# Will this change to a Trainium2 kernel pass its check?

The kernel runs 3 model parts in a row (pe, gru, lumina) on the 8 cores of one Trainium2 chip. It is written with Tile and Bass and kept as a source tree under src/, which a build step joins into one file. The check builds it, runs it in the instruction-level simulator with the race detector on, and compares the outputs with a reference. The source before the change passes.

## The change

~~~diff
--- a/src/common/banks.py
+++ b/src/common/banks.py
@@ -17,8 +17,9 @@
     ("up", (0, 1, 2, 3, 6, 7, 4, 5), "up", "up", ("mod",)),
     ("down", (0, 1, 2, 3), "down", "down", ()),
     ("rows0", (4, 7), "gru_out", "gru_out", ()),
-    ("gate_a", (0, 1), "gru", "gru", ()),
-    ("gate_b", (2, 3), "gru", "gru", ()),
+    ("gate_rx", (0, 1), "gru", "gru", ()),
+    ("gate_z", (2, 3), "gru", "gru", ()),
+    ("gate_h", (4,), "gru", "gru", ()),
     ("state", (5, 6), "down", "gru", ()),
     ("warm_gru", (7,), "gru", "gru", ()),
     ("rows1_late", (0, 1), "gru_out", "gru_out", ()),
--- a/src/gru/layer.py
+++ b/src/gru/layer.py
@@ -1,7 +1,6 @@
 from src.common import banks, tables
 from src.common.lines import Batch
 from src.gru import load, output, state, steps
-from src.gru.config import KC
 def prefetch(k):
     up = k.up_done
     for items, mark in ((load.input_weights(k), up[0]), (load.recurrent_weights(k), up[3]), (load.output_weights(k), up[5])):
@@ -15,17 +14,15 @@
     return batch
 class Entry:
     def __init__(self, k, small):
-        self.k, self.g, self.small, self.spread = k, steps.Steps(), small, None
+        self.k, self.g, self.small, self.blank = k, steps.Steps(), small, state.blank(k)
     def chunk(self, c, mark):
         if c == 0:
-            steps.first_state(self.k, self.g, self.small)
-        if c < KC:
-            self.spread = state.spread_input(self.k, c, mark)
+            state.first(self.k, self.g, self.small, self.blank)
         self.last = mark
 def run(k, entry, between=()):
     sb, g = k.sb, entry.g
-    steps.run(k, g, entry.spread, entry.last, between)
+    steps.run(k, g, entry.last, between)
     tables.use(k, tables.ATTENTION)
-    late = output.rows(k, g, 4, 2, banks.of("rows1_late")[0], [(k.dve, g.mul_n[5])], sb.g_y1[:, 1])
+    late = output.rows(k, g, 4, 2, banks.of("rows1_late")[0], [(k.dve, g.added[5])], sb.g_y1[:, 1])
     return g, late, lambda: output.rows(k, g, 0, 4, banks.of("rows1_early")[0], [(k.act, k.act.n)], sb.g_y1[:, 0])
 
--- a/src/gru/output.py
+++ b/src/gru/output.py
@@ -1,20 +1,24 @@
 from src.common.names import P
 from src.gru.config import FIRST_BLOCK, KC, SEQ
+def trail(sb, c, pair):
+    at = 64 * pair + 48
+    return sb.g_hT[:, c].rearrange("p s b -> p (s b)")[:, at : at + 32]
 def rows(k, g, first, steps, bank, free, out):
     nc, sb = k.nc, k.sb
     n, x0 = steps * SEQ, SEQ * (FIRST_BLOCK + first)
     ps = sb.bank(bank, 2)[0:n]
     for line, mark in free:
         k.pe.after(line, mark)
-    k.pe.after(k.dve, g.compact[first + steps - 1])
+    k.pe.after(k.act, g.heads[first + steps])
+    k.pe.after(k.dve, g.tails[first + steps])
     for i in range(8):
         k.stream.wait(k.pe, f"g_w_o{i}")
     marks = []
     for at, width in ((0, 512), (512, 256)):
         cols = slice(at, at + width)
         for c in range(KC):
-            lhs = sb.g_hC[:, c, first : first + steps].rearrange("p s b -> p (s b)")
-            nc.tensor.matmul(ps[:, cols], lhsT=lhs, rhs=sb.g_w_o[:, c, cols], start=(c == 0), stop=False)
+            for i in range(steps // 2):
+                nc.tensor.matmul(ps[32 * i : 32 * i + 32, cols], lhsT=trail(sb, c, first // 2 + i), rhs=sb.g_w_o[:, c, cols], start=(c == 0), stop=False)
         for c in range(at // P, (at + width) // P):
             nc.tensor.matmul(ps[:, c * P : (c + 1) * P], lhsT=sb.pe_y0[:, c, x0 : x0 + n], rhs=sb.k_ident[:, :], start=False, stop=False)
         inst = nc.tensor.matmul(ps[:, cols], lhsT=sb.k_ones[0:1, 0:n], rhs=sb.g_b_o[:, cols], start=False, stop=True)
--- a/src/gru/plan.py
+++ b/src/gru/plan.py
@@ -1,24 +1,25 @@
 from src.common.names import BF, F32, P
-from src.pe.plan import A0
+from src.pe.plan import A0, W_DN
 W0 = 4096
 G0 = A0 + 29184 + 10240
 ROWS = (
     ("g_w_in", W0, (P, 6, 2304), BF, "down", "gru"),
     ("g_w_back", W0 + 27648, (P, 6, 2304), BF, "down", "gru"),
     ("g_w_o", W0 + 55296, (P, 6, 768), BF, "down", "l_wo"),
-    ("g_h", G0, (P, 2, 192), F32, "down", "gru"),
+    ("g_h", G0, (P, 192), F32, "down", "gru"),
+    ("g_hs", G0 + 768, (P, 192), F32, "gru", "gru"),
     ("g_hb", G0 + 1536, (P, 192), BF, "down", "gru"),
-    ("g_hT", G0 + 1920, (P, 6, 7, 32), BF, "down", "gru_out"),
-    ("g_xT", G0 + 4608, (P, 6, 6, 32), BF, "down", "gru_out"),
+    ("g_hT", G0 + 1920, (P, 6, 7, 32), BF, "down", "l_wo"),
+    ("g_zh", G0 + 4608, (P, 192), F32, "gru", "gru"),
+    ("g_nu", G0 + 5376, (P, 192), F32, "gru", "gru"),
+    ("g_zhb", G0 + 6144, (P, 192), BF, "gru", "gru"),
+    ("g_nub", G0 + 6528, (P, 192), BF, "gru", "gru"),
     ("g_b_in", G0 + 6912, (1, 2304), BF, "down", "gru"),
     ("g_b_o", G0 + 11520, (1, 768), BF, "down", "l_wo"),
     ("g_r", A0 + 25856, (P, 192), F32, "gru", "gru"),
     ("g_z", A0 + 26624, (P, 192), F32, "gru", "gru"),
-    ("g_xn", A0 + 34688, (P, 2, 192), F32, "gru", "gru"),
-    ("g_u", A0 + 28160, (P, 192), F32, "gru", "gru"),
-    ("g_t", A0 + 28928, (P, 192), F32, "gru", "gru"),
-    ("g_n", A0 + 29696, (P, 192), F32, "gru", "gru"),
-    ("g_hC", A0 + 33536, (P, 6, 6, 16), BF, "gru", "l_wo"),
-    ("g_y1", A0 + 30464, (P, 2, 768), BF, "gru", "l_wo"),
+    ("g_n", A0 + 27392, (P, 192), F32, "gru", "gru"),
+    ("g_t", A0 + 28160, (P, 192), F32, "gru", "gru"),
+    ("g_y1", W_DN + 16384, (P, 2, 768), BF, "gru", "l_wo"),
 )
 
--- a/src/gru/state.py
+++ b/src/gru/state.py
@@ -1,29 +1,46 @@
 from src.common import banks
-from src.common.names import P
-from src.gru.config import EACH, FIRST_BLOCK, SEQ, STEPS
+from src.common.names import ALU, P
+from src.gru.config import EACH, GROUPS, SEQ
 BANK_A, BANK_B = banks.of("state")
-def spread_input(k, c, mark):
-    sb = k.sb
-    src = sb.pe_y0[:, c, SEQ * FIRST_BLOCK : SEQ * (FIRST_BLOCK + STEPS)].rearrange("p (s b) -> p s b", b=SEQ)
-    dst = sb.g_xT[:, c].rearrange("p s (two b) -> p s two b", two=2)
-    k.dve.after(k.dve, mark)
-    return k.dve.mark(k.nc.vector.tensor_copy(dst, src.unsqueeze(2).broadcast_to([P, STEPS, 2, SEQ])))
-def compact(k, g, s):
-    k.dve.after(k.act, g.heads[s + 1])
-    k.dve.after(k.dve, g.tails[s + 1])
-    return k.dve.mark(k.nc.vector.tensor_copy(k.sb.g_hC[:, :, s], k.sb.g_hT[:, :, s + 1, 0:SEQ]))
-def turn(k, s, ready):
+SWAP = [(i + 16) % 32 for i in range(32)]
+def columns(matrix, parity, groups=slice(0, GROUPS)):
+    return matrix.rearrange("p (j two b) -> p j two b", j=GROUPS, two=2)[:, groups, parity]
+def turn_part(k, part, matrix, parity, first, last):
     nc, sb = k.nc, k.sb
-    a, b = sb.bank_bf(BANK_A)[:, 0:P], sb.bank_bf(BANK_B)[:, 0:P]
-    for line, mark in ready:
-        k.pe.after(line, mark)
-    first = k.pe.mark(nc.tensor.transpose(a, sb.g_hb[:, 0:P], sb.k_ident[:, :]))
-    nc.tensor.transpose(b[0:64], sb.g_hb[:, P:EACH], sb.k_ident[:, :])
-    second = k.pe.mark(nc.tensor.transpose(b[64:128], sb.g_hb[:, P:EACH], sb.k_ident[:, :]))
-    k.act.after(k.pe, first)
-    head = k.act.mark(nc.scalar.copy(sb.g_hT[:, 0:4, s], a.rearrange("p (j b) -> p j b", b=32)))
-    tail = b.rearrange("p (pair odd b) -> p pair odd b", odd=2, b=32)
-    k.dve.after(k.pe, second)
-    nc.vector.tensor_copy(sb.g_hT[0:64, 4:6, s], tail[0:64, :, 0])
-    return second, head, k.dve.mark(nc.vector.tensor_copy(sb.g_hT[64:128, 4:6, s], tail[64:128, :, 1]))
+    flags = dict(start=first, stop=last, skip_group_check=True)
+    a, b = sb.bank(BANK_A)[:, 0 : GROUPS * SEQ], sb.bank(BANK_B)[:, 0 : 2 * SEQ]
+    head = k.pe.mark(nc.tensor.matmul(a, lhsT=part[:, 0:P], rhs=columns(matrix, parity), **flags))
+    for odd in range(2):
+        inst = nc.tensor.matmul(b[64 * odd : 64 * odd + 64], lhsT=part[:, P:EACH], rhs=columns(matrix, parity, slice(odd, GROUPS, 2)), **flags)
+    return head, k.pe.mark(inst)
+def keep_turned(k, g, s, marks):
+    nc, sb = k.nc, k.sb
+    at = SEQ * (s % 2)
+    dst = sb.g_hT[:, :, s, at : at + SEQ]
+    k.act.after(k.pe, marks[0])
+    g.heads[s] = k.act.mark(nc.scalar.copy(dst[:, 0:4], sb.bank(BANK_A)[:, 0 : GROUPS * SEQ].rearrange("p (j b) -> p j b", b=SEQ)))
+    k.dve.after(k.pe, marks[1])
+    g.tails[s] = k.dve.mark(nc.vector.tensor_copy(dst[:, 4:6], sb.bank(BANK_B)[:, 0 : 2 * SEQ].rearrange("p (c b) -> p c b", b=SEQ)))
+def first(k, g, small, blank):
+    small.done(k.dve)
+    small.done(k.pe)
+    g.state[-1] = k.dve.mark(k.nc.vector.tensor_copy(k.sb.g_h[:, :], k.sb.g_hb[:, :]))
+    k.act.after(k.pool, blank)
+    k.dve.after(k.pool, blank)
+    keep_turned(k, g, 0, turn_part(k, k.sb.g_hb, k.sb.k_ident, 0, True, True))
+def blank(k):
+    return k.pool.chain(k.nc.gpsimd.memset(k.sb.g_hT[:, :, :, :], 0.0))
+def turn(k, g, s, zh, new):
+    sb, parity = k.sb, (s - 1) % 2
+    k.pe.after(k.act, zh)
+    turn_part(k, sb.g_zhb, sb.k_ident, parity, True, False)
+    k.pe.after(k.dve, new)
+    keep_turned(k, g, s, turn_part(k, sb.g_nub, sb.k_minus[:, :], parity, False, True))
+def keep(k, g, s):
+    nc, sb = k.nc, k.sb
+    g.read[s] = k.dve.chain(minus_new(k, sb.g_nu[:, :]))
+    k.dve.chain(nc.vector.tensor_sub(sb.g_hs[:, :], sb.g_zh[:, :], sb.g_nu[:, :]))
+    g.state[s] = k.dve.mark(nc.vector.stream_shuffle(sb.g_h[:, :], sb.g_hs[:, :], SWAP))
+def minus_new(k, out):
+    return k.nc.vector.scalar_tensor_tensor(out=out, in0=k.sb.g_z[:, :], scalar=1.0, in1=k.sb.g_n[:, :], op0=ALU.subtract, op1=ALU.mult)
 
--- a/src/gru/steps.py
+++ b/src/gru/steps.py
@@ -2,103 +2,87 @@
 from src.common.names import ACT
 from src.common.warm import warm
 from src.gru import state
-from src.gru.config import EACH, GROUPS, KC, STEPS
-BANKS_A, BANKS_B, BANK_SPARE = banks.of("gate_a"), banks.of("gate_b"), banks.of("warm_gru")
-AHEAD = 3
-GATES = {"r": slice(0, 1), "z": slice(1, 2), "r n": slice(0, 3, 2), "z n": slice(1, 3)}
+from src.gru.config import EACH, FIRST_BLOCK, GROUPS, KC, SEQ, STEPS
+BANKS_RX, BANKS_Z, BANK_H, BANK_SPARE = banks.of("gate_rx"), banks.of("gate_z"), banks.of("gate_h"), banks.of("warm_gru")
+GATES = {"r": slice(0, 1), "z": slice(1, 2), "n": slice(2, 3), "r n": slice(0, 3, 2)}
+FILL = ((5, 1), (7, 1))
 class Steps:
     def __init__(self):
-        self.sig_z, self.mul_n, self.copied, self.turned, self.heads, self.tails = {}, {}, {}, {}, {}, {}
-        self.new, self.compact = {}, {}
-def products(k, lhs, w, gates, out, start, bias=None, chunks=range(KC)):
-    nc, cols = k.nc, GATES[gates]
+        self.heads, self.tails, self.state, self.read, self.added = {}, {}, {}, {}, {}
+def by_gate(k, lhs, rows, gates, out, start, stop):
+    cols = GATES[gates]
     n = EACH * len(range(3)[cols])
-    for c in chunks:
-        by_gate = w[:, c].rearrange("p (g n) -> p g n", g=3)
-        for j in range(GROUPS):
-            rhs = by_gate[:, cols, EACH * j : EACH * (j + 1)]
-            inst = nc.tensor.matmul(out[32 * j : 32 * j + 32, 0:n], lhsT=lhs[:, c], rhs=rhs, start=start and c == 0, stop=c == KC - 1, skip_group_check=True)
-    if bias is not None:
-        by_gate = bias.rearrange("p (g n) -> p g n", g=3)
-        for j in range(GROUPS):
-            rhs = by_gate[:, cols, EACH * j : EACH * (j + 1)]
-            inst = nc.tensor.matmul(out[32 * j : 32 * j + 32, 0:n], lhsT=k.sb.k_ones[0:1, 0:32], rhs=rhs, start=False, stop=True, skip_group_check=True)
+    gate = rows.rearrange("p (g n) -> p g n", g=3)
+    for j in range(GROUPS):
+        rhs = gate[:, cols, EACH * j : EACH * (j + 1)]
+        inst = k.nc.tensor.matmul(out[32 * j : 32 * j + 32, 0:n], lhsT=lhs, rhs=rhs, start=start, stop=stop, skip_group_check=True)
+    return inst
+def input_pieces(k, pair, gates, out):
+    sb, x0 = k.sb, SEQ * (FIRST_BLOCK + 2 * pair)
+    calls = [lambda c=c: by_gate(k, sb.pe_y0[:, c, x0 : x0 + 2 * SEQ], sb.g_w_in[:, c], gates, out, c == 0, False) for c in range(KC)]
+    return [*calls, lambda: by_gate(k, sb.k_ones[0:1, 0:32], sb.g_b_in[:, :], gates, out, False, True)]
+def pair_pieces(k, pair):
+    return [*input_pieces(k, pair, "r n", k.sb.bank(BANKS_RX[pair % 2])), *input_pieces(k, pair, "z", k.sb.bank(BANKS_Z[pair % 2]))]
+def of_state(k, s, gate, out, start):
+    for c in range(KC):
+        inst = by_gate(k, k.sb.g_hT[:, c, s], k.sb.g_w_back[:, c], gate, out, start and c == 0, c == KC - 1)
     return k.pe.mark(inst)
-def input_r(k, g, s, part):
-    sb = k.sb
-    k.pe.after(k.dve, g.mul_n.get(s - 2))
-    chunks, bias = (range(AHEAD), None) if part == 0 else (range(AHEAD, KC), sb.g_b_in[:, :])
-    products(k, sb.g_xT[:, :, s], sb.g_w_in, "r", sb.bank(BANKS_A[s % 2]), True, bias, chunks)
-def input_zn(k, g, s):
-    sb = k.sb
-    k.pe.after(k.act, g.sig_z.get(s - 2))
-    return products(k, sb.g_xT[:, :, s], sb.g_w_in, "z n", sb.bank(BANKS_B[s % 2]), True, sb.g_b_in[:, :])
-def keep_xn(k, g, s, mark):
-    sb = k.sb
-    k.act.after(k.pe, mark)
-    k.act.after(k.dve, g.new.get(s - 2))
-    g.copied[s] = k.act.mark(k.nc.scalar.copy(sb.g_xn[:, s % 2], sb.bank(BANKS_B[s % 2])[:, EACH : 2 * EACH]))
-def state_part(k, g, s):
-    sb, h = k.sb, k.sb.g_hT[:, :, s]
+def products(k, g, s):
+    sb, pair = k.sb, s // 2
+    rx, z, h = sb.bank(BANKS_RX[pair % 2]), sb.bank(BANKS_Z[pair % 2]), sb.bank(BANK_H)
     k.pe.after(k.act, g.heads[s])
     k.pe.after(k.dve, g.tails[s])
-    first = products(k, h, sb.g_w_back, "r n", sb.bank(BANKS_A[s % 2]), False)
-    k.pe.after(k.act, g.copied[s])
-    return first, products(k, h, sb.g_w_back, "z", sb.bank(BANKS_B[s % 2]), False)
+    pieces = pair_pieces(k, 0) if s == 0 else []
+    for call in pieces[: KC + 1]:
+        call()
+    for i in range(8):
+        k.stream.wait(k.pe, f"g_w_back{i}")
+    marks = [of_state(k, s, "r", rx, False), of_state(k, s, "n", h, s % 2 == 0)]
+    for call in pieces[KC + 1 :]:
+        call()
+    return [*marks, of_state(k, s, "z", z, False)]
 def gates(k, g, s, marks):
     nc, sb = k.nc, k.sb
-    a, b = sb.bank(BANKS_A[s % 2]), sb.bank(BANKS_B[s % 2])
-    old = sb.g_h[:, s % 2]
+    rx, z, h = sb.bank(BANKS_RX[s // 2 % 2]), sb.bank(BANKS_Z[s // 2 % 2]), sb.bank(BANK_H)
     k.act.after(k.pe, marks[0])
-    sig_r = k.act.mark(nc.scalar.activation(out=sb.g_r[:, :], in_=a[:, 0:EACH], func=ACT.Sigmoid))
-    k.act.after(k.pe, marks[1])
-    k.act.after(k.dve, g.new.get(s - 1))
-    g.sig_z[s] = k.act.mark(nc.scalar.activation(out=sb.g_z[:, :], in_=b[:, 0:EACH], func=ACT.Sigmoid))
+    sig_r = k.act.mark(nc.scalar.activation(out=sb.g_r[:, :], in_=rx[:, 0:EACH], func=ACT.Sigmoid))
     k.dve.after(k.act, sig_r)
-    g.mul_n[s] = k.dve.chain(nc.vector.tensor_mul(sb.g_t[:, :], sb.g_r[:, :], a[:, EACH : 2 * EACH]))
-    k.act.after(k.dve, k.dve.mark(nc.vector.tensor_add(sb.g_t[:, :], sb.g_t[:, :], sb.g_xn[:, s % 2])))
+    k.dve.after(k.pe, marks[1])
+    k.dve.chain(nc.vector.tensor_mul(sb.g_t[:, :], sb.g_r[:, :], h[:, 0:EACH]))
+    g.added[s] = k.dve.mark(nc.vector.tensor_add(sb.g_t[:, :], sb.g_t[:, :], rx[:, EACH : 2 * EACH]))
+    k.act.after(k.pe, marks[2])
+    k.act.after(k.dve, g.read.get(s - 1))
+    sig_z = k.act.mark(nc.scalar.activation(out=sb.g_z[:, :], in_=z[:, 0:EACH], func=ACT.Sigmoid))
+    k.act.after(k.dve, g.added[s])
     tanh = k.act.mark(nc.scalar.activation(out=sb.g_n[:, :], in_=sb.g_t[:, :], func=ACT.Tanh))
+    k.dve.after(k.act, sig_z)
+    k.dve.after(k.dve, g.state[s - 1])
+    k.act.after(k.dve, k.dve.mark(nc.vector.tensor_mul(sb.g_zh[:, :], sb.g_z[:, :], sb.g_h[:, :])))
+    zh = k.act.mark(nc.scalar.copy(sb.g_zhb[:, :], sb.g_zh[:, :]))
     k.dve.after(k.act, tanh)
-    k.dve.chain(nc.vector.tensor_sub(sb.g_u[:, :], old, sb.g_n[:, :]))
-    k.dve.after(k.act, g.sig_z[s])
-    k.dve.chain(nc.vector.tensor_mul(sb.g_u[:, :], sb.g_u[:, :], sb.g_z[:, :]))
-    k.dve.after(k.pe, g.turned[s])
-    return k.dve.mark(nc.vector.tensor_add(sb.g_hb[:, :], sb.g_n[:, :], sb.g_u[:, :]))
-def keep_state(k, g, s):
-    sb = k.sb
-    g.new[s] = k.dve.mark(k.nc.vector.tensor_add(sb.g_h[:, (s + 1) % 2], sb.g_n[:, :], sb.g_u[:, :]))
-    k.act.after(k.dve, g.new[s])
-    k.dve.after(k.dve, g.new[s])
-def first_state(k, g, small):
-    small.done(k.dve)
-    small.done(k.pe)
-    first = k.dve.mark(k.nc.vector.tensor_copy(k.sb.g_h[:, 0], k.sb.g_hb[:, :]))
-    g.turned[0], g.heads[0], g.tails[0] = state.turn(k, 0, [])
-    k.dve.after(k.dve, first)
-def run(k, g, spread, y_last, between):
+    return zh, k.dve.mark(state.minus_new(k, sb.g_nub[:, :]))
+def run(k, g, y_last, between):
     for i in range(2):
         k.stream.wait(k.pe, f"g_w_in{i}")
-    k.pe.after(k.dve, spread)
     k.pe.after(k.dve, y_last)
-    input_r(k, g, 0, 0)
-    input_r(k, g, 0, 1)
-    keep_xn(k, g, 0, input_zn(k, g, 0))
-    for i in range(8):
-        k.stream.wait(k.pe, f"g_w_back{i}")
+    pieces = []
     for s in range(STEPS):
-        ready = gates(k, g, s, state_part(k, g, s))
-        if s + 1 < STEPS:
-            mark = input_zn(k, g, s + 1)
-            input_r(k, g, s + 1, 0)
-        else:
-            warm(k, BANK_SPARE, 9)
+        zh, new = gates(k, g, s, products(k, g, s))
+        if s % 2 == 0 and s + 2 < STEPS:
+            pieces = pair_pieces(k, s // 2 + 1)
+        ahead, behind = FILL[s % 2]
+        for call in pieces[:ahead]:
+            call()
+        if not pieces:
+            warm(k, BANK_SPARE, 3 if s + 1 < STEPS else 5)
         if s < len(between):
             between[s]()
-        g.turned[s + 1], g.heads[s + 1], g.tails[s + 1] = state.turn(k, s + 1, [(k.dve, ready)])
-        keep_state(k, g, s)
+        state.turn(k, g, s + 1, zh, new)
+        for call in pieces[ahead : ahead + behind]:
+            call()
+        pieces = pieces[ahead + behind :]
         if s + 1 < STEPS:
-            input_r(k, g, s + 1, 1)
-            keep_xn(k, g, s + 1, mark)
-        g.compact[s] = state.compact(k, g, s)
+            state.keep(k, g, s)
+    assert not pieces
     return g
 
--- a/src/lumina/plan.py
+++ b/src/lumina/plan.py
@@ -59,7 +59,7 @@
     ("l_yn", V0 + 30464, (32, 1536), BF, "l_down", "end"),
 )
 PROJECT_USE = (
-    "k_mats", "k_eps", "v_cols", "pe_y0", "pe_y0n", "g_w_o", "g_hC", "g_b_o", "g_y1", "l_angn", "l_angx", "l_cosT", "l_sinT", "l_mod", "l_g1",
+    "k_mats", "k_eps", "v_cols", "pe_y0", "pe_y0n", "g_w_o", "g_hT", "g_b_o", "g_y1", "l_angn", "l_angx", "l_cosT", "l_sinT", "l_mod", "l_g1",
     "l_g2", "l_nall", "l_hT", "l_w_qkv", "l_sq", "l_ln", "l_rs", "l_qg", "l_t1", "l_t2", "l_qa", "l_ka", "l_va",
 )
 HEADS_USE = ("k_mats", "k_minus", "l_qa", "l_ka", "l_va", "l_m2", "l_PT", "l_lnr", "l_rl", "l_mix", "l_w_o", "l_send", "l_recv")
~~~

## Review

The diff routes its orders through k.dve.chain, k.dve.mark and k.pool.chain, and src/gru/layer.py imports Batch from src.common.lines. What do mark, chain and after do in src/common/lines.py: which semaphore do they raise, by how much, and does chain also wait on the engine's own instruction?

~~~text
$ cat -n src/common/lines.py | sed -n '1,70p'
1	class Line:
2	    def __init__(self, tc, engine, name):
3	        self.e, self.name = engine, name
4	        self.sem = tc.alloc_semaphore(f"line_{name}")
5	        self.n = 0
6	        self.seen = {}
7	    def mark(self, inst):
8	        inst.then_inc(self.sem, 1)
9	        self.n += 1
10	        return self.n
11	    def chain(self, inst):
12	        value = self.mark(inst)
13	        self.after(self, value)
14	        return value
15	    def after(self, line, value):
16	        if value and self.seen.get(line.name, 0) < value:
17	            self.e.wait_ge(line.sem, value)
18	            self.seen[line.name] = value
19	class Batch:
20	    def __init__(self, tc, name):
21	        self.name, self.sem, self.n = name, tc.alloc_semaphore(f"batch_{name}"), 0
22	    def load(self, engine, out, in_):
23	        engine.dma_start(out=out, in_=in_).then_inc(self.sem, 16)
24	        self.n += 16
25	        return self
26	    def done(self, line):
27	        if line.seen.get(self.name, 0) < self.n:
28	            line.e.wait_ge(self.sem, self.n)
29	            line.seen[self.name] = self.n
~~~

Lines 7-18 of src/common/lines.py answer: mark adds one to the line's own semaphore, chain also waits on that count, after skips counts already seen. The diff adds gate_h on bank 4 beside rows0 (4, 7). Hazards: bank 4 shared with another phase, moved tiles over live bytes, the blanking memset, k_minus contents. Which names hold banks 4 to 7 in which phases?

~~~text
$ cat -n src/common/banks.py | sed -n '1,70p'
1	from src.common.stages import STAGES
2	ROWS = (
3	    ("tile", (0, 1), "start", "qkv", ()),
4	    ("q", (2,), "start", "qkv", ()),
5	    ("k", (3,), "start", "qkv", ()),
6	    ("pair", (4, 5), "start", "qkv", ()),
7	    ("v", (6,), "start", "qkv", ()),
8	    ("spare", (7,), "start", "qkv", ()),
9	    ("max", (0, 1, 2, 3), "qkv", "att", ("tile", "q", "k")),
10	    ("score", (4, 5), "att", "att", ()),
11	    ("out", (6, 7), "att", "att", ()),
12	    ("own", (2, 3), "wo", "wo", ()),
13	    ("wo", (0, 1, 2, 3), "wo", "wo", ("own",)),
14	    ("norm", (4, 5), "wo", "wo", ()),
15	    ("mod", (7,), "wo", "up", ()),
16	    ("warm_wo", (6,), "wo", "wo", ()),
17	    ("up", (0, 1, 2, 3, 6, 7, 4, 5), "up", "up", ("mod",)),
18	    ("down", (0, 1, 2, 3), "down", "down", ()),
19	    ("rows0", (4, 7), "gru_out", "gru_out", ()),
20	    ("gate_a", (0, 1), "gru", "gru", ()),
21	    ("gate_b", (2, 3), "gru", "gru", ()),
22	    ("state", (5, 6), "down", "gru", ()),
23	    ("warm_gru", (7,), "gru", "gru", ()),
24	    ("rows1_late", (0, 1), "gru_out", "gru_out", ()),
25	    ("turn_x", (5,), "gru_out", "l_in", ()),
26	    ("turn_n", (6, 0), "gru_out", "l_in", ("rows1_late",)),
27	    ("angles", (7,), "l_in", "l_in", ()),
28	    ("pack", (0, 1, 2), "l_qkv", "l_qkv", ()),
29	    ("mean", (3, 4, 5), "l_qkv", "l_qkv", ()),
30	    ("rows1_early", (3, 4), "l_qkv", "l_qkv", ("mean",)),
31	    ("l_v", (6, 7), "l_qkv", "l_qkv", ()),
32	    ("l_score", (0, 1, 2), "l_att", "l_att", ()),
33	    ("l_max", (3, 4, 5), "l_att", "l_att", ()),
34	    ("l_out", (3, 4, 5), "l_att", "l_att", ("l_max",)),
35	    ("l_row", (6, 7), "l_att", "l_att", ()),
36	    ("warm_att", (7,), "l_att", "l_att", ("l_row",)),
37	    ("part", (0, 1, 2, 6), "l_wo", "l_wo", ()),
38	    ("sum", (7, 0), "l_wo", "l_wo", ("part",)),
39	    ("l_norm", (3, 4), "l_wo", "l_wo", ()),
40	    ("warm_wo2", (5,), "l_wo", "l_wo", ()),
41	    ("gate", (0, 2), "l_ff", "l_ff", ()),
42	    ("gated", (1, 6), "l_ff", "l_ff", ()),
43	    ("part2", (3, 4, 5, 7), "l_down", "l_down", ()),
44	    ("sum2", (0, 6), "l_down", "l_down", ()),
45	    ("rows2", (1, 2), "l_down", "l_down", ()),
46	)
47	def checked(rows):
48	    stage, table = STAGES.index, {}
49	    for i, (name, banks, first, last, _) in enumerate(rows):
50	        for other, others, a, b, _ in rows[:i]:
51	            meet = stage(first) <= stage(b) and stage(a) <= stage(last) and set(banks) & set(others)
52	            assert not meet or other in rows[i][4], (other, name)
53	        table[name] = banks
54	    return table
55	TABLE = checked(ROWS)
56	def of(name):
57	    banks = TABLE[name]
58	    return banks[0] if len(banks) == 1 else banks
~~~

The diff moves g_n to A0 + 27392, g_y1 to W_DN + 16384 and keeps g_hT until l_wo at G0 + 1920, where G0 is A0 + 39424. Which planned rows in src lie at offsets from A0, V0, W_DN, W0 or G0, and in which phases?

~~~text
$ grep -rnE '^(A0|W_DN|W0|G0|V0|[A-Z_0-9]+ = .*(A0|W_DN|V0))|(A0|W_DN) *\+|"(down|gru|gru_out|l_wo)", *"[a-z_]+"\)|PHASES' src
src/pe/plan.py:3:X_TILES = W_DN + 45056
src/pe/plan.py:10:    ("w_dn_tail", W_DN + DN_HEAD * 2048, (P, 32 - DN_HEAD, 1024), BF, "att", "down"),
src/pe/plan.py:13:    ("pe_hn", W_DN + 32768, (P, 4, 1024), BF, "start", "qkv"),
src/pe/plan.py:14:    ("pe_qb", A0 + 24576, (P, 2, 512), BF, "start", "qkv"),
src/pe/plan.py:15:    ("pe_t1", A0 + 26624, (P, 2, 512), BF, "start", "qkv"),
src/pe/plan.py:16:    ("pe_t2", W_DN + 40960, (P, 2, 512), BF, "start", "qkv"),
src/pe/plan.py:17:    ("pe_cvb", A0 + 28672, (P, P), F32, "start", "qkv"),
src/pe/plan.py:18:    ("pe_qa", A0 + 29184, (P, 2, 1280), BF, "start", "att"),
src/pe/plan.py:19:    ("pe_ka", A0 + 34304, (P, 2, 1280), BF, "start", "att"),
src/pe/plan.py:20:    ("pe_va", A0 + 39424, (P, 10, 256), BF, "start", "att"),
src/pe/plan.py:21:    ("pe_cosT", A0 + 44544, (P, 1280), BF, "start", "qkv"),
src/pe/plan.py:22:    ("pe_sinT", A0 + 47104, (P, 1280), BF, "start", "qkv"),
src/pe/plan.py:23:    ("pe_mixall", A0 + 49664, (P, 8, 160), BF, "start", "wo"),
src/pe/plan.py:24:    ("v_bqkv", A0 + 53504, (1, 3, P), BF, "start", "qkv"),
src/pe/plan.py:25:    ("pe_angn", A0 + 52224, (P, 2, 10, 32), BF, "start", "qkv"),
src/pe/plan.py:26:    ("pe_angx", W_DN + 43008, (P, 8, 2, 32, 2), BF, "start", "qkv"),
src/pe/plan.py:28:    ("pe_PT1", A0 + 10240, (P, 10, 512), BF, "att", "att"),
src/pe/plan.py:29:    ("pe_m2", A0 + 20480, (P, 2, 4, 2), F32, "att", "att"),
src/pe/plan.py:30:    ("pe_m1", A0 + 20608, (P, 2, 4), BF, "att", "att"),
src/pe/plan.py:31:    ("pe_ln", A0 + 20672, (P, 512), F32, "att", "att"),
src/pe/plan.py:32:    ("pe_rl", A0 + 22720, (P, 512), F32, "att", "att"),
src/pe/plan.py:33:    ("pe_mix", A0 + 24768, (P, 8, 160), BF, "att", "wo"),
src/pe/plan.py:34:    ("pe_xo", A0 + 44544, (P, 2, 1024), BF, "att", "att"),
src/pe/plan.py:35:    ("pe_xT", A0 + 52224, (P, 8, 160), BF, "att", "wo"),
src/pe/plan.py:37:    ("pe_x2b", A0 + 5120, (P, 8, 160), BF, "wo", "wo"),
src/pe/plan.py:38:    ("pe_c", A0 + 7680, (P, 8, 160), F32, "wo", "wo"),
src/pe/plan.py:39:    ("pe_sq", A0 + 12800, (P, 8, 160), BF, "wo", "wo"),
src/pe/plan.py:40:    ("pe_h2", A0 + 15360, (P, 8, 160), BF, "wo", "up"),
src/pe/plan.py:41:    ("pe_rstd", A0 + 17920, (P, 2, 160), F32, "wo", "wo"),
src/pe/plan.py:42:    ("pe_hid", A0 + 29184, (P, 32, 160), BF, "up", "down"),
src/pe/plan.py:43:    ("pe_y0", A0 + 19200, (P, 8, 160), BF, "down", "l_in"),
src/pe/plan.py:44:    ("pe_y0n", A0 + 21760, (P, 2, 1024), BF, "down", "l_qkv"),
src/gru/plan.py:3:W0 = 4096
src/gru/plan.py:4:G0 = A0 + 29184 + 10240
src/gru/plan.py:6:    ("g_w_in", W0, (P, 6, 2304), BF, "down", "gru"),
src/gru/plan.py:7:    ("g_w_back", W0 + 27648, (P, 6, 2304), BF, "down", "gru"),
src/gru/plan.py:8:    ("g_w_o", W0 + 55296, (P, 6, 768), BF, "down", "l_wo"),
src/gru/plan.py:9:    ("g_h", G0, (P, 2, 192), F32, "down", "gru"),
src/gru/plan.py:10:    ("g_hb", G0 + 1536, (P, 192), BF, "down", "gru"),
src/gru/plan.py:11:    ("g_hT", G0 + 1920, (P, 6, 7, 32), BF, "down", "gru_out"),
(73 lines in all)
~~~

The bank rows put gate_h on bank 4 in stage gru, rows0 (4, 7) in gru_out and up on bank 4 in up, so checked refuses nothing there by stage; the meaning of stages was not shown. The offset list was cut before src/lumina/plan.py, which the diff also edits. Which lumina tiles lie at G0 + 1920 to G0 + 4608, at A0 + 27392 and at W_DN + 16384, and from which stage?

~~~text
$ cat -n src/lumina/plan.py | sed -n '1,72p'
1	from src.common.names import BF, F32, P
2	from src.pe.plan import A0
3	W0 = 68608
4	V0 = 4096
5	L0, L1 = A0, A0 + 29184 + 18048
6	ROWS = (
7	    ("l_w_qkv", W0, (P, 12, 576), BF, "down", "l_qkv"),
8	    ("l_w_o", W0 + 13824, (P, 2, 1536), BF, "down", "l_wo"),
9	    ("l_w_mod0", A0 + 29184, (P, 12, 640), BF, "wo", "wo"),
10	    ("l_w_mod3", A0 + 44544, (P, 12, 128), BF, "wo", "wo"),
11	    ("l_w_mod1", 4096, (P, 12, 256), BF, "att", "wo"),
12	    ("l_w_mod2", A0 + 20736, (P, 12, 128), BF, "wo", "wo"),
13	    ("l_w_gate", W0 + 47616, (P, 12, 512), BF, "gru", "l_ff"),
14	    ("l_w_up", W0 + 59904, (P, 12, 512), BF, "gru", "l_ff"),
15	    ("l_w_down", W0 + 72192, (P, 4, 1536), BF, "gru", "l_down"),
16	    ("l_silu", 3264, (P, 12), BF, "start", "wo"),
17	    ("l_modown", 3296, (P, 9), F32, "start", "gru"),
18	    ("l_mod", 3360, (P, 8, 9), F32, "start", "end"),
19	    ("l_g1", 3648, (P, 12), F32, "start", "end"),
20	    ("l_g2", 3712, (P, 12), F32, "start", "end"),
21	    ("l_th", 3776, (P, 12), F32, "start", "gru"),
22	    ("l_c0", 3872, (P, 12), F32, "start", "gru"),
23	    ("l_n", L0, (P, 768), BF, "l_in", "l_in"),
24	    ("l_nT", L0 + 1536, (P, 6, 32), BF, "l_in", "l_in"),
25	    ("l_nall", L0 + 7680, (P, 8, 6, 32), BF, "up", "l_in"),
26	    ("l_xT", L1, (P, 6, 32), BF, "l_in", "l_wo"),
27	    ("l_angx", W0 + 84480, (P, 8, 2, 32, 2), BF, "gru", "l_in"),
28	    ("l_angn", W0 + 86528, (P, 2, 2, 32), BF, "gru", "l_in"),
29	    ("l_cosT", W0 + 86784, (P, 256), BF, "gru", "l_qkv"),
30	    ("l_sinT", W0 + 87296, (P, 256), BF, "gru", "l_qkv"),
31	    ("l_recv", V0, (P, 8, 384), BF, "l_in", "l_down"),
32	    ("l_h2all", V0 + 6144, (P, 8, 12, 32), BF, "l_in", "l_ff"),
33	    ("l_hT", V0 + 12288, (P, 12, 256), BF, "l_in", "l_qkv"),
34	    ("l_sq", V0 + 18432, (P, 3, 256), BF, "l_qkv", "l_qkv"),
35	    ("l_rs", V0 + 19968, (P, 3, 256), F32, "l_qkv", "l_qkv"),
36	    ("l_ln", V0 + 23040, (P, 3, 256), F32, "l_qkv", "l_qkv"),
37	    ("l_qg", V0 + 26112, (P, 3, 256), BF, "l_qkv", "l_qkv"),
38	    ("l_t1", V0 + 27648, (P, 3, 256), BF, "l_qkv", "l_qkv"),
39	    ("l_t2", V0 + 29184, (P, 3, 256), BF, "l_qkv", "l_qkv"),
40	    ("l_qa", V0 + 30720, (P, 3, 256), BF, "l_in", "l_att"),
41	    ("l_ka", V0 + 32256, (P, 3, 256), BF, "l_in", "l_att"),
42	    ("l_va", V0 + 33792, (P, 2, 3, 128), BF, "l_in", "l_att"),
43	    ("l_PT", V0 + 35328, (P, 3, 2, 256), BF, "l_att", "l_att"),
44	    ("l_lnr", V0 + 38400, (P, 2, 256), F32, "l_att", "l_att"),
45	    ("l_rl", V0 + 40448, (P, 2, 256), F32, "l_att", "l_att"),
46	    ("l_m2", V0 + 42496, (P, 6), BF, "l_att", "l_att"),
47	    ("l_mix", V0 + 42528, (P, 2, 256), BF, "l_att", "l_wo"),
48	    ("l_send", V0 + 43552, (P, 8, 12, 32), BF, "l_wo", "l_down"),
49	    ("l_x2", V0 + 18432, (P, 12, 32), F32, "l_wo", "l_down"),
50	    ("l_x2b", V0 + 19968, (P, 12, 32), BF, "l_wo", "l_wo"),
51	    ("l_c", V0 + 20736, (P, 12, 32), F32, "l_wo", "l_wo"),
52	    ("l_sq2", V0 + 22272, (P, 12, 32), BF, "l_wo", "l_wo"),
53	    ("l_rstd", V0 + 23040, (P, 2, 32), F32, "l_wo", "l_wo"),
54	    ("l_h2", V0 + 23296, (P, 12, 32), BF, "l_wo", "l_wo"),
55	    ("l_hid", V0 + 24064, (P, 4, 256), BF, "l_ff", "l_down"),
56	    ("l_sg", V0 + 26112, (P, 2, 256), F32, "l_ff", "l_ff"),
57	    ("l_c2", V0 + 28160, (P, 12, 32), F32, "l_down", "l_down"),
58	    ("l_y", V0 + 29696, (P, 12, 32), BF, "l_down", "end"),
59	    ("l_yn", V0 + 30464, (32, 1536), BF, "l_down", "end"),
60	)
61	PROJECT_USE = (
62	    "k_mats", "k_eps", "v_cols", "pe_y0", "pe_y0n", "g_w_o", "g_hC", "g_b_o", "g_y1", "l_angn", "l_angx", "l_cosT", "l_sinT", "l_mod", "l_g1",
63	    "l_g2", "l_nall", "l_hT", "l_w_qkv", "l_sq", "l_ln", "l_rs", "l_qg", "l_t1", "l_t2", "l_qa", "l_ka", "l_va",
64	)
65	HEADS_USE = ("k_mats", "k_minus", "l_qa", "l_ka", "l_va", "l_m2", "l_PT", "l_lnr", "l_rl", "l_mix", "l_w_o", "l_send", "l_recv")
66	MIDDLE_USE = ("k_mats", "k_eps", "l_mod", "l_g2", "l_recv", "l_x2", "l_xT", "l_x2b", "l_c", "l_sq2", "l_rstd", "l_h2", "l_h2all")
67	TAIL_USE = (
68	    "k_mats", "l_mod", "l_recv", "l_x2", "l_h2all", "l_w_gate", "l_w_up", "l_w_down", "l_sg", "l_hid", "l_send", "l_c2", "l_y", "l_yn",
69	)
~~~

The offsets list showed pe_hid at A0 + 29184 until down, but not W_DN's own value. The diff writes k.pool.chain, k_minus, k_ident and output.rows. Where are k_minus, k_ident, DN_HEAD and STAGES defined, where is Entry built, and where are the ident and minus tiles filled and by which engine?

~~~text
$ grep -rnE 'k_minus|k_mats|k_ident *=|"k_ident"|[^_]W_DN *=|^A0 *=|^V0 *=|A0, |DN_HEAD *=|STAGES *=|Entry\(|\.compact|mul_n|rows0"|output\.rows|pool *=|\.chunk\(' src
src/pe/layer.py:63:    entry = gru_layer.Entry(k, gru_layer.small_loads(k, [(k.pe, k.wo_done)]))
src/pe/mlp.py:6:BANKS, BANKS_DOWN, BANKS_ROWS = banks.of("up"), banks.of("down"), banks.of("rows0")
src/pe/plan.py:4:DN_HEAD = 16
src/pe/plan.py:12:    ("pe_hT", A0, (P, 8, 1280), BF, "start", "qkv"),
src/pe/plan.py:27:    ("pe_PT0", A0, (P, 10, 512), BF, "att", "att"),
src/pe/plan.py:36:    ("pe_x2", A0, (P, 8, 160), F32, "wo", "down"),
src/gru/output.py:9:    k.pe.after(k.dve, g.compact[first + steps - 1])
src/gru/layer.py:29:    late = output.rows(k, g, 4, 2, banks.of("rows1_late")[0], [(k.dve, g.mul_n[5])], sb.g_y1[:, 1])
src/gru/layer.py:30:    return g, late, lambda: output.rows(k, g, 0, 4, banks.of("rows1_early")[0], [(k.act, k.act.n)], sb.g_y1[:, 0])
src/gru/steps.py:11:        self.sig_z, self.mul_n, self.copied, self.turned, self.heads, self.tails = {}, {}, {}, {}, {}, {}
src/gru/steps.py:12:        self.new, self.compact = {}, {}
src/gru/steps.py:29:    k.pe.after(k.dve, g.mul_n.get(s - 2))
src/gru/steps.py:58:    g.mul_n[s] = k.dve.chain(nc.vector.tensor_mul(sb.g_t[:, :], sb.g_r[:, :], a[:, EACH : 2 * EACH]))
src/gru/steps.py:102:        g.compact[s] = state.compact(k, g, s)
src/common/stages.py:1:STAGES = ("start", "qkv", "att", "wo", "up", "down", "gru", "gru_out", "l_in", "l_qkv", "l_att", "l_wo", "l_ff", "l_down", "end")
src/common/warm.py:2:    rhs = k.sb.k_mats[:, :, :].rearrange("p a b -> p (a b)")
src/common/banks.py:19:    ("rows0", (4, 7), "gru_out", "gru_out", ()),
src/common/consts.py:5:    ("k_mats", 0, (P, 4, P), BF, "start", "end"),
src/common/consts.py:6:    ("k_minus", 1024, (P, P), BF, "start", "end"),
src/common/consts.py:18:    sb.k_ident, sb.k_turn, sb.k_head, sb.k_ones = (sb.k_mats[:, i] for i in range(4))
src/common/consts.py:23:    batch.load(nc.scalar, sb.k_mats[:, :, :].rearrange("p a b -> p (a b)"), packed[:, :])
src/common/consts.py:24:    batch.load(nc.scalar, sb.k_minus[:, :], minus[:, :])
src/common/softmax.py:27:        inst = nc.tensor.matmul(ps[:, i * P : (i + 1) * P], lhsT=m[:, i : i + 1], rhs=k.sb.k_minus[:, :], start=True, stop=True)
src/lumina/plan.py:4:V0 = 4096
src/lumina/plan.py:5:L0, L1 = A0, A0 + 29184 + 18048
src/lumina/plan.py:62:    "k_mats", "k_eps", "v_cols", "pe_y0", "pe_y0n", "g_w_o", "g_hC", "g_b_o", "g_y1", "l_angn", "l_angx", "l_cosT", "l_sinT", "l_mod", "l_g1",
src/lumina/plan.py:65:HEADS_USE = ("k_mats", "k_minus", "l_qa", "l_ka", "l_va", "l_m2", "l_PT", "l_lnr", "l_rl", "l_mix", "l_w_o", "l_send", "l_recv")
src/lumina/plan.py:66:MIDDLE_USE = ("k_mats", "k_eps", "l_mod", "l_g2", "l_recv", "l_x2", "l_xT", "l_x2b", "l_c", "l_sq2", "l_rstd", "l_h2", "l_h2all")
src/lumina/plan.py:68:    "k_mats", "l_mod", "l_recv", "l_x2", "l_h2all", "l_w_gate", "l_w_up", "l_w_down", "l_sg", "l_hid", "l_send", "l_c2", "l_y", "l_yn",
~~~

src/lumina/plan.py puts l_w_mod0 (A0 + 29184, 12*640*2 = 15360 bytes, stage wo) over g_hT's A0 + 41344 to A0 + 44032, and pe_va (A0 + 39424, 5120 bytes) held it until att. src/pe/layer.py line 63 builds Entry, hence state.blank, after k.wo_done is named for the loads. What precedes line 63 on k.pool, and is it ordered behind readers of l_w_mod0?

~~~text
$ cat -n src/pe/layer.py | sed -n '25,84p'
25	def run(k):
26	    nc, sb = k.nc, k.sb
27	    loads = start(k)
28	    loads.x[TILES - 1].done(k.sp)
29	    for key, out, in_ in (*load.output_weights(k), *load.up_weights(k), *load.down_weights(k)[:4]):
30	        k.stream.push(key, out, in_)
31	    projected, s = first.run(k, loads)
32	    k.pe.after(k.act, projected.angles)
33	    k.cols = vectors.turn(k, loads.late, project.BANK_SPARE)
34	    silu = mod.condition(k, (k.pool, k.cols))
35	    attention.run(k, projected, s)
36	    k.sp.after(k.dve, projected.turns[2, 0].done)
37	    load.own_rows(k, loads.own)
38	    for key, out, in_ in (*load.down_weights(k)[4:], *lumina_load.mod_weights(k)[:1]):
39	        k.stream.push(key, out, in_)
40	    warm(k, attention.BANKS_SCORE[1], 12)
41	    mod_loads = lumina_load.mod_weights(k)
42	    k.x.arrived(k.sp, "mix2")
43	    for (key, out, in_), free in zip(mod_loads[1:3], ((k.pe, s.weighed[2, 1, 9]), (k.dve, s.divided[2, 1]))):
44	        k.stream.push(key, out, in_, [free])
45	    x_mark = output.own_transposed(k, loads.own, (s.max_ring.read[s.max_ring.count - 1],) * 2)
46	    k.stream.push(*mod_loads[3], [(k.dve, x_mark)])
47	    def idle(i):
48	        if i == 0:
49	            k.pe.after(k.dve, s.divided[2, 1])
50	            mod.columns(k, silu, (6, 7))
51	            warm(k, banks.of("warm_wo"), 4)
52	        else:
53	            k.mod = mod.columns(k, silu, (0, 1, 2, 3, 4, 5, 8))
54	            warm(k, banks.of("warm_wo"), 4)
55	    h2 = output.run(k, x_mark, s, idle)
56	    tables.use(k, tables.GELU)
57	    act, x2_mark = mlp.up(k, h2, (mod.BANK, mod.send(k, k.mod, h2)))
58	    tables.use(k, tables.GATES)
59	    for line in (k.act, k.dve):
60	        k.x.departed(line, k.x.sent)
61	    gru_layer.prefetch(k)
62	    lumina_layer.prefetch_early(k)
63	    entry = gru_layer.Entry(k, gru_layer.small_loads(k, [(k.pe, k.wo_done)]))
64	    return mlp.down(k, act, x2_mark, entry.chunk), entry
~~~

state.blank issues gpsimd.memset with no wait of its own, and l_w_mod0, pe_va and pe_hid have held or neighbour its bytes. Where do src's lines issue on k.pool or nc.gpsimd, set wo_done, write and read pe_va, or set W_DN?

~~~text
$ grep -rnE '\bpool\b|gpsimd|wo_done|l_w_mod0|pe_va\b|W_DN\b.*=|import.*W_DN|barrier|k\.drain|l_w_mod\{' src
src/main.py:17:        self.pool, self.sp = Line(tc, nc.gpsimd, "pool"), Line(tc, nc.sync, "sp")
src/main.py:19:        self.up_done, self.wo_done, self.down_done, self.cols, self.mod, self.norms, self.send_free = {}, 0, 0, 0, 0, None, 0
src/pe/first.py:10:    k.pool.chain(nc.gpsimd.memset(sb.pe_va[:, :, 64:192], 1.0))
src/pe/first.py:11:    k.pool.chain(nc.gpsimd.memset(sb.pe_qa[64:128, :, :], 0.0))
src/pe/first.py:12:    return k.pool.chain(nc.gpsimd.memset(sb.pe_ka[64:128, :, :], 1.0))
src/pe/first.py:32:            loads.angles.done(k.pool)
src/pe/norm.py:19:    k.pool.after(k.dve, s.stats[t])
src/pe/norm.py:20:    k.pool.chain(nc.gpsimd.tensor_scalar_add(rs, sb.v_mv[:, slot, 1:2], EPS))
src/pe/norm.py:21:    s.roots[t] = k.pool.mark(consts.inverse_root(k, rs, 1))
src/pe/norm.py:24:    k.dve.after(k.pool, s.roots[t])
src/pe/output.py:22:    k.dve.after(k.pool, k.cols)
src/pe/output.py:44:    k.wo_done = k.pe.n
src/pe/layer.py:34:    silu = mod.condition(k, (k.pool, k.cols))
src/pe/layer.py:63:    entry = gru_layer.Entry(k, gru_layer.small_loads(k, [(k.pe, k.wo_done)]))
src/pe/project.py:80:        inst = nc.vector.tensor_tensor(out=sb.pe_va[:, a : a + tiles, at : at + 64], in0=ps[:, :, 64 * h : 64 * h + 64], in1=add, op=ALU.add)
src/pe/plan.py:2:W_QKV, W_O, W_UP, W_DN, A0 = 4096, 10240, 26624, 92160, 157696
src/pe/plan.py:20:    ("pe_va", A0 + 39424, (P, 10, 256), BF, "start", "att"),
src/pe/attention.py:46:        s.weighed[j, h, u] = softmax.value_unit(k, sb.bank(BANKS_OUT[h])[:, 0:n], sb.pe_va[:, u, h * P : h * P + P], probs[:, u, 0:n], s.scored[job, t], u == 0, u == TILES - 1)
src/pe/attention.py:64:        k.pool.after(k.dve, s.divided[job])
src/pe/attention.py:70:    k.pe.after(k.pool, p.blank)
src/gru/layer.py:13:        k.pool.after(line, mark)
src/gru/load.py:13:    batch.load(nc.gpsimd, sb.g_b_in[:, :], ins["gru_b_in"][:].rearrange("(r n) -> r n", r=1))
src/gru/load.py:14:    batch.load(nc.gpsimd, sb.g_b_o[:, :], ins["gru_b_o"][:].rearrange("(r n) -> r n", r=1))
src/gru/load.py:18:            batch.load(nc.gpsimd, sb.g_hb[at : at + 16, :], ins["gru_h0"][:, EACH * j : EACH * (j + 1)])
src/schedule.py:28:        k.x.arrived(k.pool, enter.NALL[1])
src/schedule.py:47:        k.x.departed(k.pool, k.x.sent)
src/common/sections.py:7:    lines = (k.pe, k.act, k.dve, k.pool)
src/common/results.py:10:            k.pool.after(line, mark)
src/common/consts.py:25:    nc.gpsimd.memset(sb.k_neghalf[:, :], -0.5)
src/common/consts.py:27:        inst = nc.gpsimd.memset(sb.k_eps[:, i : i + 1], eps)
src/common/consts.py:28:    k.pool.chain(inst)
src/common/consts.py:33:    return k.nc.gpsimd.tensor_tensor(out=x, in0=x, in1=k.sb.k_neghalf[0:rows, :].broadcast_to([rows, n]), op=ALU.pow)
src/common/rope.py:7:        k.pool.after(k.pe, self.turned)
src/common/rope.py:12:                spread = k.pool.mark(nc.gpsimd.tensor_copy(self.wide[:, 4 * i : 4 * i + n, h], src))
src/common/rope.py:13:        k.pe.after(k.pool, spread)
src/common/vectors.py:55:    k.pool.after(k.act, k.act.mark(nc.scalar.copy(sb.v_cols[:, 0:n], ps)))
src/common/vectors.py:56:    nc.gpsimd.tensor_mul(sb.v_bols[:, :], col(k, "pe_b_o", 0, 8), col(k, "pe_ls_a", 0, 8))
src/common/vectors.py:57:    return k.pool.chain(nc.gpsimd.tensor_mul(sb.v_bdls[:, :], col(k, "pe_b_down", 0, 8), col(k, "pe_ls_m", 0, 8)))
src/common/exchange.py:10:        self.nc.gpsimd.remote_dma_broadcast_einops(dst, src, sem, self.left, **pattern)
src/common/exchange.py:11:        self.sent += self.nc.gpsimd.remote_dma_broadcast_local_sem_inc
(64 lines in all)
~~~

src/gru/layer.py line 13 gives k.pool.after(line, mark), likely inside small_loads, which runs before Entry's body, and src/pe/output.py line 44 sets wo_done = k.pe.n. W_DN is 92160, so g_y1 is 108544 to 111616. Do the mod.columns reads of l_w_mod0 in idle sit before line 44 with a counted mark?

~~~text
$ cat -n src/pe/output.py | sed -n '14,75p'
14	            inst = nc.tensor.transpose(ps[:, i, P:OWN], sb.pe_xo[0:32, 1, c * P : (c + 1) * P], sb.k_ident[0:32, 0:32])
15	        k.dve.after(k.pe, k.pe.mark(inst))
16	        mark = k.dve.mark(nc.vector.tensor_copy(sb.pe_xT[:, 4 * half : 4 * half + 4], ps))
17	    return mark
18	def run(k, x_mark, attention, idle):
19	    nc, sb = k.nc, k.sb
20	    bias = sb.v_bols[:, :].unsqueeze(2).broadcast_to([P, KC, OWN])
21	    k.dve.after(k.dve, x_mark)
22	    k.dve.after(k.pool, k.cols)
23	    for h in range(2):
24	        k.dve.after(k.pe, attention.weighed[2, h, 9])
25	    added = k.dve.mark(nc.vector.tensor_tensor(out=sb.pe_x2[:, :, :], in0=sb.pe_xT[:, :, :], in1=bias, op=ALU.add))
26	    for j in range(3):
27	        k.x.arrived(k.pe, f"mix{j}")
28	    for i in range(2):
29	        k.stream.wait(k.pe, f"w_o{i}")
30	    k.pe.after(k.dve, x_mark)
31	    read, parts = {}, []
32	    for m in range(KC):
33	        ps = sb.bank(BANKS[m % 4])[:, 0:OWN]
34	        k.pe.after(k.dve, read.get(m - 4))
35	        for r in range(KC):
36	            inst = nc.tensor.matmul(ps, lhsT=sb.w_o[:, r, m * P : (m + 1) * P], rhs=sb.pe_mixall[:, r], start=(r == 0), stop=(r == KC - 1))
37	        k.dve.after(k.pe, k.pe.mark(inst))
38	        k.dve.after(k.dve, added)
39	        read[m] = k.dve.mark(
40	            nc.vector.scalar_tensor_tensor(out=sb.pe_x2[:, m], in0=ps, scalar=vectors.col(k, "pe_ls_a", m), in1=sb.pe_x2[:, m], op0=ALU.mult, op1=ALU.add)
41	        )
42	        k.act.after(k.dve, read[m])
43	        parts.append((sb.pe_x2b[:, m], k.act, k.act.mark(nc.scalar.copy(sb.pe_x2b[:, m], sb.pe_x2[:, m]))))
44	    k.wo_done = k.pe.n
45	    return norm.feature_norm(
46	        k, sb.pe_x2[:, :, :], read[KC - 1], parts, sb.pe_c[:, :, :], sb.pe_sq[:, :, :], sb.pe_rstd[:, 1], sb.pe_rstd[:, 0], KC, OWN, WIDTH,
47	        consts.eps(k, EPS), BANKS_NORM, sb.pe_h2[:, :, :], lambda i: vectors.col(k, "pe_g_m", i), lambda i: vectors.col(k, "pe_b_m", i), idle,
48	    )
~~~

The grep pointed to src/schedule.py lines 28 and 47, which use k.pool, and to src/common/sections.py, while the diff edits PROJECT_USE. What does src/schedule.py pass as between to the GRU run, and when does the later row call run?

~~~text
$ cat -n src/schedule.py | sed -n '1,70p'
1	from concourse import mybir
2	from src.common import banks, tables
3	from src.common.results import Rows
4	from src.common.sections import passage, trunk
5	from src.common.warm import warm
6	from src.gru import layer as gru
7	from src.lumina import enter, plan
8	from src.lumina import layer as lumina
9	from src.lumina import mlp as mlp_of_lumina
10	from src.pe import layer as pe
11	from src.pe import mlp
12	def run(k):
13	    with k.tc.manual_schedule(engines={mybir.EngineType.SP}):
14	        stages(k)
15	def stages(k):
16	    sb = k.sb
17	    y0, y1, y2 = Rows(k, "y0", 160, 1024), Rows(k, "y1", 96, 768), Rows(k, "y2", 32, 1536)
18	    with trunk(k, "trunk"):
19	        y, entry = pe.run(k)
20	        angles = lumina.Angles(k)
21	        g, late, early = gru.run(k, entry, [lambda: None, lambda: lumina.prefetch_late(k)])
22	        x = enter.norm_and_send(k, g, late)
23	    with passage(k, "project", plan.PROJECT_USE, (), (y0, y1)):
24	        ones = enter.blank(k)
25	        wide, narrow = mlp.rows(k, y)
26	        k.pe.after(k.dve, narrow)
27	        angles.make(k)
28	        k.x.arrived(k.pool, enter.NALL[1])
29	        y0.send(k, 0, 128, sb.pe_y0n[:, 0], (k.act, wide))
30	        y0.send(k, 128, 32, sb.pe_y0n[0:32, 1], (k.dve, narrow))
31	        turns, v = lumina.project_heads(k, angles.mark, ones)
32	        y1.send(k, 64, 32, sb.g_y1[0:32, 1], (k.act, late[1]))
33	        y1.send(k, 0, 64, sb.g_y1[0:64, 0], (k.act, early()[1]))
34	    with passage(k, "heads", plan.HEADS_USE):
35	        lumina.weigh_heads(k, turns, v)
36	    with passage(k, "middle", plan.MIDDLE_USE, (y0, y1)):
37	        x2 = lumina.middle(k, x)
38	        for out in (y0, y1):
39	            out.arrived(k, k.sp)
40	        k.x.arrived(k.sp, "h2b")
41	        warm(k, banks.of("warm_wo2"), 12)
42	        tables.use(k, tables.SILU)
43	    y0.store(k, k.outs[0], 10)
44	    y1.store(k, k.outs[1], 6)
45	    with passage(k, "tail", plan.TAIL_USE, (y2,)):
46	        mlp_of_lumina.run(k, x2, lambda cols, ready: y2.send(k, 0, 32, sb.l_yn[:, cols], ready, cols=cols))
47	        k.x.departed(k.pool, k.x.sent)
48	        y2.arrived(k, k.sp)
49	    y2.store(k, k.outs[2], 2)
~~~

src/pe/output.py answers: wo_done is taken at line 44, before feature_norm receives idle at line 47, so it does not count idle's matmuls. src/schedule.py line 21 passes an empty function and prefetch_late. Where are mod.send and the exchange's send defined, what does Pool wait for there, and where are k_minus's values made?

~~~text
$ grep -rnE 'def columns|def send|def small_loads|l_w_mod|minus\b.*(=|eye)|eye\(|stream_shuffle|x\.send\(|\.e\.wait_ge|gpsimd\.wait_ge|for line, mark in|def arrived|def departed|pool\.after' src
src/pe/norm.py:19:    k.pool.after(k.dve, s.stats[t])
src/pe/mlp.py:10:    for line, mark in ready:
src/pe/project.py:35:    for line, mark in ready:
src/pe/attention.py:64:        k.pool.after(k.dve, s.divided[job])
src/gru/output.py:7:    for line, mark in free:
src/gru/layer.py:10:def small_loads(k, free):
src/gru/layer.py:12:    for line, mark in free:
src/gru/layer.py:13:        k.pool.after(line, mark)
src/gru/state.py:18:    for line, mark in ready:
src/common/lines.py:17:            self.e.wait_ge(line.sem, value)
src/common/lines.py:28:            line.e.wait_ge(self.sem, self.n)
src/common/stream.py:11:            self.sp.e.wait_ge(self.sems[lane], 16 * (i // LANES))
src/common/stream.py:12:        for line, mark in free:
src/common/stream.py:22:            line.e.wait_ge(self.sems[lane], value)
src/common/results.py:7:    def send(self, k, at, n, src, *ready, cols=slice(None)):
src/common/results.py:9:        for line, mark in ready:
src/common/results.py:10:            k.pool.after(line, mark)
src/common/results.py:11:        k.x.send(key, self.buf[:, at : at + n, cols], src, repeat="R p f -> S R p f")
src/common/results.py:13:    def arrived(self, k, line):
src/common/consts.py:12:    ident, turn, head = np.eye(P), np.zeros((P, P)), np.zeros((P, P))
src/common/consts.py:22:    minus = nc.inline_tensor((-np.eye(P)).astype(ml_dtypes.bfloat16), name="const_minus")
src/common/rope.py:7:        k.pool.after(k.pe, self.turned)
src/common/vectors.py:55:    k.pool.after(k.act, k.act.mark(nc.scalar.copy(sb.v_cols[:, 0:n], ps)))
src/common/exchange.py:6:    def send(self, key, dst, src, behind=None, **pattern):
src/common/exchange.py:18:    def arrived(self, line, key):
src/common/exchange.py:21:            line.e.wait_ge(sem, value)
src/common/exchange.py:23:    def departed(self, line, sent):
src/common/exchange.py:25:            line.e.wait_ge(self.left, sent)
src/common/softmax.py:27:        inst = nc.tensor.matmul(ps[:, i * P : (i + 1) * P], lhsT=m[:, i : i + 1], rhs=k.sb.k_minus[:, :], start=True, stop=True)
src/lumina/reduce.py:11:def send(k, key, spreads, behind):
src/lumina/reduce.py:14:    for line, mark in spreads[-2:]:
src/lumina/reduce.py:15:        k.pool.after(line, mark)
src/lumina/output.py:36:        k.pool.after(k.dve, mark)
src/lumina/plan.py:9:    ("l_w_mod0", A0 + 29184, (P, 12, 640), BF, "wo", "wo"),
src/lumina/plan.py:10:    ("l_w_mod3", A0 + 44544, (P, 12, 128), BF, "wo", "wo"),
src/lumina/plan.py:11:    ("l_w_mod1", 4096, (P, 12, 256), BF, "att", "wo"),
src/lumina/plan.py:12:    ("l_w_mod2", A0 + 20736, (P, 12, 128), BF, "wo", "wo"),
src/lumina/mod.py:12:    k.pool.after(*cols)
src/lumina/mod.py:13:    k.pool.after(k.act, k.act.mark(nc.scalar.activation(out=sb.l_th[:, :], in_=cond, func=ACT.Tanh, scale=0.5)))
src/lumina/mod.py:19:    w, key, at = {5: (sb.l_w_mod2, "l_mod2", 0), 6: (sb.l_w_mod1, "l_mod0", 0), 7: (sb.l_w_mod1, "l_mod0", 1), 8: (sb.l_w_mod3, "l_mod3", 0)}.get(
(49 lines in all)
~~~

src/common/consts.py line 22 answers: k_minus holds minus the identity, so zhb minus nub gives z*h + (1-z)*n. The listing reached src/lumina/mod.py line 19, where the weights are picked, but not that file's send. In src/lumina, on which mark does Pool wait before sending the modulation, and does anything read a field of g that Steps drops, such as g.turned or g.new?

~~~text
$ grep -rnE '\bg\.[a-z_]+[.\[(]|\bsb\.g_|k\.pool|l_modown|def (send|columns|norm_and_send)|x\.send|l_w_mod0|wait_ge|, g\)' src/lumina
src/lumina/reduce.py:11:def send(k, key, spreads, behind):
src/lumina/reduce.py:15:        k.pool.after(line, mark)
src/lumina/reduce.py:17:    k.x.scatter(f"{key}{half}", dst, k.sb.l_send[:, :, chunks].rearrange("p s m t -> p s (m t)"), (k.pool, behind))
src/lumina/output.py:36:        k.pool.after(k.dve, mark)
src/lumina/output.py:37:        k.x.gather(f"h2{'ab'[half]}", sb.l_h2all[:, :, chunks].rearrange("p r c t -> p r (c t)"), sb.l_h2[:, chunks].rearrange("p c t -> p (c t)"), (k.pool, "att1"))
src/lumina/plan.py:9:    ("l_w_mod0", A0 + 29184, (P, 12, 640), BF, "wo", "wo"),
src/lumina/plan.py:17:    ("l_modown", 3296, (P, 9), F32, "start", "gru"),
src/lumina/mod.py:12:    k.pool.after(*cols)
src/lumina/mod.py:13:    k.pool.after(k.act, k.act.mark(nc.scalar.activation(out=sb.l_th[:, :], in_=cond, func=ACT.Tanh, scale=0.5)))
src/lumina/mod.py:14:    k.pool.chain(nc.gpsimd.tensor_mul(sb.l_c0[:, :], sb.l_th[:, :], cond))
src/lumina/mod.py:15:    k.pool.chain(nc.gpsimd.tensor_add(sb.l_c0[:, :], sb.l_c0[:, :], cond))
src/lumina/mod.py:16:    return k.pool.mark(nc.gpsimd.tensor_scalar_mul(sb.l_silu[:, :], sb.l_c0[:, :], 0.5))
src/lumina/mod.py:20:        j, (sb.l_w_mod0, "l_mod1", j)
src/lumina/mod.py:22:    k.pe.after(k.pool, silu)
src/lumina/mod.py:27:def columns(k, silu, blocks):
src/lumina/mod.py:31:def send(k, mark, past):
src/lumina/mod.py:33:        k.pool.after(line, m)
src/lumina/mod.py:36:    k.pool.after(k.dve, read := k.dve.mark(nc.vector.tensor_add(sb.l_modown[:, :], sb.bank(BANK)[:, 0:9], vectors.col(k, "lumina_b_mod", 0, 9))))
src/lumina/mod.py:37:    k.x.gather("mod", sb.l_mod[:, :, :], sb.l_modown[:, :])
src/lumina/enter.py:17:def norm_and_send(k, g, rows_marks):
src/lumina/enter.py:19:    y = sb.g_y1[0:32, 1]
src/lumina/enter.py:27:    k.pool.after(k.dve, stats)
src/lumina/enter.py:28:    k.pool.chain(nc.gpsimd.tensor_scalar_add(rs, sb.v_mv[0:32, 0, 1:2], EPS))
src/lumina/enter.py:29:    root = k.pool.mark(consts.inverse_root(k, rs, 1, 32))
src/lumina/enter.py:30:    k.dve.after(k.pool, root)
src/lumina/enter.py:36:    k.pe.after(k.act, g.heads[6])
src/lumina/enter.py:37:    k.pe.after(k.dve, g.tails[6])
src/lumina/enter.py:41:        k.pool.after(copier, turn(k, sb.l_n[0:32, cols], (k.dve, marks[i]), BANKS_N[i], sb.l_nT[:, chunks], copier))
src/lumina/enter.py:42:        k.x.gather(NALL[i], sb.l_nall[:, :, chunks].rearrange("p r c t -> p r (c t)"), sb.l_nT[:, chunks].rearrange("p c t -> p (c t)"), (k.pool, "mod"))
src/lumina/enter.py:46:    k.pool.after(k.pe, k.down_done)
src/lumina/enter.py:51:    batch.done(k.pool)
src/lumina/load.py:13:    parts = ((sb.l_w_mod1, 768, 256), (sb.l_w_mod0, 0, 640), (sb.l_w_mod2, 640, 128), (sb.l_w_mod3, 1024, 128))
~~~

src/lumina/mod.py line 36 answers: Pool waits for a Vector read of the modulation bank before the send, and the src/lumina lines printed take heads[6] and tails[6] of g and no dropped field. The diff's only new instruction kind read so far is nc.vector.stream_shuffle(g_h, g_hs, SWAP). Which argument is destination, and which mask does the library accept?

~~~text
$ grep -rnE 'stream_shuffle|[Ss]huffle.*(mask|dtype|32|quadrant)|StreamShuffle' lib/concourse
(library or docs, not printed)
~~~

The library's stubs answer part: lib/concourse/bass_primitives_rust.pyi line 672 takes destination, source, then a mask list of integers, which matches the diff's call; accepted dtypes and partition rules were not shown and stay open, though a 32-entry F32 shuffle is likely accepted.

## Verdict

1. The change packs two steps into 32 rows, turns z*h and (z-1)*n by matmul with identity and k_minus, and swaps row halves by shuffle. consts.py line 22 makes k_minus minus the identity: signs agree.
2. Risk that weighs most: Pool's memset of g_hT over l_w_mod0's bytes. wo_done (pe/output.py line 44) precedes idle's matmuls, so it does not cover them. But pe/layer.py line 57 runs mod.send before line 63, and mod.py line 36 makes Pool wait for Vector's read of the modulation bank; that Vector waits for PE there is likely, its line was not printed.
3. Memory: g_y1 (108544 to 111616) misses l_w_gate (116224 on) and w_dn_tail (from 124928). g_n fits between g_z's end and g_t, both A0 offsets 27392 and 28160. g_hT to l_wo meets no printed lumina row.
4. Bank 4: stage table gives up, then gru, then gru_out; the late rows, on banks 0 and 1, wait for added[5], heads[6], tails[6].
5. Vector's own order, by lines.py 11-18: keep's chain waits for every earlier Vector mark, so g_zh and g_nu are ready; state[s-1] precedes the next use of g_h; read[s-1] guards g_z and g_n.
6. Waits form no cycle: in a step with fillers, 5 or 7 precede the turn and one follows it, and the waits in gates and turn name marks issued earlier. Fillers are 6 + 8 = 14, equal to 7 + 7.
7. Open: shuffle dtype rules, rounding tolerance, the unprinted lines; all likely harmless.

Forecast: passes.

## The check

~~~text
tile_stack_pe_gru_lumina.py: 46 modules, 1845 lines
Relative error of output 0 in the simulator: 2.944e-03
Relative error of output 1 in the simulator: 4.073e-03
Relative error of output 2 in the simulator: 4.520e-03
1 passed
~~~

## What the pass rests on

The check answers that the changed kernel passes, with relative errors 2.944e-03, 4.073e-03 and 4.520e-03. The diff puts a third reading of g_z, for g_nu, behind the turn, so Scalar may reach the next g_z while Vector still reads the old. Does taking away the wait on g.read.get(s - 1) before the second Sigmoid bring out a race on g_z?

In gates, the wait on g.read.get(s - 1) keeps Scalar's Sigmoid of step s from overwriting g_z while keep of step s - 1 still reads it on Vector for g_nu. PE's products of step s wait for heads[s] and tails[s], and the tail copy is marked on Vector before keep's read, so the marks that Scalar takes from PE do not cover that read; the wait on g.added[s] comes after this Sigmoid. Without the wait the write and the read of g_z are unordered.

~~~diff
--- a/src/gru/steps.py
+++ b/src/gru/steps.py
@@ -51,7 +51,6 @@
     k.dve.chain(nc.vector.tensor_mul(sb.g_t[:, :], sb.g_r[:, :], h[:, 0:EACH]))
     g.added[s] = k.dve.mark(nc.vector.tensor_add(sb.g_t[:, :], sb.g_t[:, :], rx[:, EACH : 2 * EACH]))
     k.act.after(k.pe, marks[2])
-    k.act.after(k.dve, g.read.get(s - 1))
     sig_z = k.act.mark(nc.scalar.activation(out=sb.g_z[:, :], in_=z[:, 0:EACH], func=ACT.Sigmoid))
     k.act.after(k.dve, g.added[s])
     tanh = k.act.mark(nc.scalar.activation(out=sb.g_n[:, :], in_=sb.g_t[:, :], func=ACT.Tanh))
~~~

Data race: the race detector should report RaceCondition on g_z, between Scalar's Sigmoid write of step 1 and Vector's scalar_tensor_tensor read in keep of step 0. The build should still succeed.

~~~text
tile_stack_pe_gru_lumina.py: 46 modules, 1844 lines
E   concourse.bass_interp.WorkerRaceCondition: Worker process crashed during simulation: 1 (exit code 1), 2 (exit code 1), 3 (exit code 1), 4 (exit code 1), 5 (exit code 1), 6 (exit code 1), 7 (exit code 1), 8 (exit code 1)
E   Worker 1 raised bass_rust.RaceCondition: Single-core race (core 0)
E   WRITE(timed_kernel/g_z_169) without proper synchronization with prior op READ(timed_kernel/g_z_169) which is DVE instruction #174, but this WRITE is only synchronized with DVE instructions through #173.
E   Prior Instruction I-2686 : DVE TensorScalarPtr out=[dt.float32@timed_kernel/g_nu_163_set:[[192, 128], [1, 192]]] in=[dt.float32@timed_kernel/g_z_169_set:[[192, 128], [1, 192]], 1, dt.float32@timed_kernel/g_n_170_set:[[192, 128], [1, 192]]] op0=AluOpType.subtract reverse0=False op1=AluOpType.mult reverse1=False apply_transpose=False is_tensor_scalar_addr=False is_scalar_tensor_tensor=True is_tensor_tensor_scan=False negate_second_output=False  update:S[line_dve]++1 layer=timed_kernel
E   Current Instruction I-2773 : ACT Activation wait:S[line_pe]>=253 out=[dt.float32@timed_kernel/g_z_169_set:[[192, 128], [1, 192]]] in=[dt.float32@psum_banks_set+1024:[[4096, 128], [1, 192]], 0, 1, 0] func=ActivationFunctionType.Sigmoid  update:S[line_act]++1 layer=timed_kernel
E   Prior READ AP: PhysicalAccessPattern(ap=[[192, 128], [1, 192]], offset=0, dtype=dt.float32, dynamic_ap_info=None, memref='timed_kernel/g_z_169', memsetref='timed_kernel/g_z_169_set', shape_register=None, bass_ap=None)
E   Current WRITE AP: PhysicalAccessPattern(ap=[[192, 128], [1, 192]], offset=0, dtype=dt.float32, dynamic_ap_info=None, memref='timed_kernel/g_z_169', memsetref='timed_kernel/g_z_169_set', shape_register=None, bass_ap=None)
E   Shadow view of prior READ:1754
E   Shadow view of current WRITE:1754
E   Prior Instruction Traceback:
E     File "test_sim_stack_pe_gru_lumina.py", line 1161, in test_tile_stack_pe_gru_lumina
E       _rtest()
E     File "test_sim_stack_pe_gru_lumina.py", line 867, in test_tile_stack_pe_gru_lumina
E       _ret = tile_stack_pe_gru_lumina_kernel(tc, ins, outs)
E     File "src/main.py:35, in tile_stack_pe_gru_lumina_kernel
E       schedule__run(k)
E     File "src/schedule.py:14, in schedule__run
E       schedule__stages(k)
E     File "src/schedule.py:21, in schedule__stages
E       g, late, early = gru_layer__run(k, entry, [lambda: None, lambda: lumina_layer__prefetch_late(k)])
E     File "src/gru/layer.py:24, in gru_layer__run
E       gru_steps__run(k, g, entry.last, between)
E     File "src/gru/steps.py:84, in gru_steps__run
E       gru_state__keep(k, g, s)
E     File "src/gru/state.py:41, in gru_state__keep
E       g.read[s] = k.dve.chain(gru_state__minus_new(k, sb.g_nu[:, :]))
E     File "src/gru/state.py:45, in gru_state__minus_new
E       return k.nc.vector.scalar_tensor_tensor(out=out, in0=k.sb.g_z[:, :], scalar=1.0, in1=k.sb.g_n[:, :], op0=common_names__ALU.subtract, op1=common_names__ALU.mult)
E   Current Instruction Traceback:
E     File "test_sim_stack_pe_gru_lumina.py", line 1161, in test_tile_stack_pe_gru_lumina
E       _rtest()
E     File "test_sim_stack_pe_gru_lumina.py", line 867, in test_tile_stack_pe_gru_lumina
E       _ret = tile_stack_pe_gru_lumina_kernel(tc, ins, outs)
E     File "src/main.py:35, in tile_stack_pe_gru_lumina_kernel
E       schedule__run(k)
E     File "src/schedule.py:14, in schedule__run
E       schedule__stages(k)
E     File "src/schedule.py:21, in schedule__stages
E       g, late, early = gru_layer__run(k, entry, [lambda: None, lambda: lumina_layer__prefetch_late(k)])
E     File "src/gru/layer.py:24, in gru_layer__run
...
E     File "src/gru/steps.py:54, in gru_steps__gates
E       sig_z = k.act.mark(nc.scalar.activation(out=sb.g_z[:, :], in_=z[:, 0:gru_config__EACH], func=common_names__ACT.Sigmoid))
E   caused by RuntimeError: in instruction I-2773: OpDebugInfo(OpDebugInfoData { op_name: None, tensorizer_id: None, filename: Some("tile_stack_pe_gru_lumina.py"), lineno: Some(392), bass_funcname: Some("gru_steps__gates"), kernel_name: Some("test_tile_stack_pe_gru_lumina:timed_kernel"), 
E   (The other workers' errors are in this exception's `raised`, and on stderr.)
1 failed
~~~

## Why

In src/gru/steps.py, Scalar's second Sigmoid overwrites the g_z that keep in src/gru/state.py reads on Vector after the turn of the step before; the wait on g.read.get(s - 1), a count of Vector's semaphore line_dve, orders the two. With that wait taken away, worker 1 raised RaceCondition: the write was synchronized with Vector only through instruction #173, and the read was #174. The write's own wait, line_pe at 253, did not cover it. With the wait the changed kernel passed. The runs do not test apart the memset of g_hT, bank 4, the moved tiles and the shuffle. In these sources the check passed where the Sigmoid writing g_z waited for a Vector mark at or behind the previous step's last read of g_z, and failed where that wait was missing.

Read before the verdict: src/common/lines.py:1-70, src/common/banks.py:1-70, src/lumina/plan.py:1-72, src/pe/layer.py:25-84, src/pe/output.py:14-75, src/schedule.py:1-70.
